# Will this change to a Trainium2 kernel pass its check?

The kernel runs 3 model parts in a row (pythia, gemma, granited) on the 8 cores of one Trainium2 chip. It is written with Tile and Bass and kept as a source tree under src/, which a build step joins into one file. The check builds it, runs it in the instruction-level simulator with the race detector on, and compares the outputs with a reference. The source before the change passes.

## The change

~~~diff
--- a/src/gemma/down.py
+++ b/src/gemma/down.py
@@ -10,7 +10,12 @@
 ORDER = [(r, g, j) for some in (range(6), (6, 7)) for g in range(NG) for r in some for j in range(3)]
 def product(k, t):
     z = k.bank("down", [P, COLS])
-    accumulate(k.nc, z[:], [(k.hid[t, g][:, r, j, :], k.w_down[9 * r + 3 * g + j]) for r, g, j in ORDER])
+    pairs = [(k.hid[t, g][:, r, j, :], k.w_down[9 * r + 3 * g + j]) for r, g, j in ORDER]
+    first = len(ORDER) // 3 if t == 2 else len(ORDER)
+    accumulate(k.nc, z[:], pairs[:first], last=first == len(ORDER))
+    if t == 2:
+        finish(k, 0)
+        accumulate(k.nc, z[:], pairs[first:], first=False)
     my_share(k, t, "z", z[:])
     k.last_part = times(k.nc, k.zg[t % 2][:], z[:], k.g_m2[:])
 def finish(k, t):
@@ -32,10 +37,10 @@
     for t in range(NT):
         product(k, t)
         share(k, t, "z")
-        if t:
+        if t == 0:
+            k.ex_hid.settle()
+        if t > 1:
             finish(k, t - 1)
-        else:
-            k.ex_hid.settle()
         yield
 def finish_last(k):
     finish(k, NT - 1)
--- a/src/gemma/heads.py
+++ b/src/gemma/heads.py
@@ -17,13 +17,13 @@
     for g, engine in enumerate(("dve", "act", "dve")):
         transpose_x(k, 0, (g,), engine)
     input_stats(k, 0)
-def first_pair(k):
+def first_keys(k):
     for g, engine in enumerate(("dve", "act", "dve")):
         transpose_x(k, 1, (g,), engine)
+    run(project_k(k, 0))
+def first_values(k):
     input_stats(k, 1)
     input_scale(k, 0)
-def k_and_v(k):
-    run(project_k(k, 0))
     k.rot0, k.rot1 = rotary_tables(k, 0), rotary_tables(k, 1)
     run(k.rot0, 1)
     run(project_v(k, 0))
--- a/src/schedule.py
+++ b/src/schedule.py
@@ -4,7 +4,7 @@
 from src.gemma import plan as gemma_plan
 from src.gemma.down import down, finish_last, next_rows, store_tile
 from src.gemma.gate_up import later_groups
-from src.gemma.heads import attention, first_pair, first_tile, k_and_v, open_kv, second_pair
+from src.gemma.heads import attention, first_keys, first_tile, first_values, open_kv, second_pair
 from src.gemma.middle import first_group, output_projections
 from src.granited import loads as granited_loads
 from src.granited import plan as granited_plan
@@ -39,10 +39,10 @@
     k.loads.advance()
     open_kv(k)
     first_tile(k)
+    first_keys(k)
     run(parts)
-    first_pair(k)
     k.loads.advance()
-    k_and_v(k)
+    first_values(k)
     p.sums.settle()
     second_pair(k)
     return k
@@ -62,10 +62,10 @@
     run(tiles, 1)
     run(steps, 1)
     k.loads.advance(g.last_part)
-    store_tile(g, 0)
     run(tiles, 1)
     run(steps)
     k.loads.advance(g.last_part)
+    store_tile(g, 0)
     store_tile(g, 1)
     run(tiles)
     k.loads.advance(g.last_part)
~~~

## Review

The change splits the accumulation in product of src/gemma/down.py, moves finish, and reorders schedule.py. What do product, finish, down and the store steps in down.py do, line by line?

~~~text
$ cat -n src/gemma/down.py | sed -n '1,80p'
1	from src.common.base import F32, P
2	from src.common.exchange import open_block, row_halves
3	from src.common.handover import store
4	from src.common.matmul import accumulate
5	from src.common.vector import add_scaled, times
6	from src.gemma.config import COLS, D, NG, NT
7	from src.gemma.consts import row_gain
8	from src.gemma.oproj import my_share, scale, share
9	from src.gemma.plan import allocate_down
10	ORDER = [(r, g, j) for some in (range(6), (6, 7)) for g in range(NG) for r in some for j in range(3)]
11	def product(k, t):
12	    z = k.bank("down", [P, COLS])
13	    accumulate(k.nc, z[:], [(k.hid[t, g][:, r, j, :], k.w_down[9 * r + 3 * g + j]) for r, g, j in ORDER])
14	    my_share(k, t, "z", z[:])
15	    k.last_part = times(k.nc, k.zg[t % 2][:], z[:], k.g_m2[:])
16	def finish(k, t):
17	    add_scaled(k.nc, k.out_mine[t][:], k.zg[t % 2][:], scale(k, t, "z"), k.x1[:, t, :])
18	    rows = k.out_rows[t]
19	    if t:
20	        k.ex_out.root(rows, k.out_mine[t][:], lambda rank: rows[:, rank, :])
21	    else:
22	        k.ex_out.all_gather(row_halves(lambda rank, part: rows[part, rank, :], k.out_mine[t]), rows, 32)
23	def store_tile(k, t):
24	    store(k, k.nc.sync, slice(P * t, P * t + P), slice(0, D), k.out_rows[t][:].rearrange("p r c -> p (r c)"))
25	def next_rows(k):
26	    return k.out_rows[0][0:32].rearrange("p r c -> p (r c)")[:, 0:2048]
27	def down(k):
28	    allocate_down(k)
29	    k.map.free("xs")
30	    k.g_m2 = row_gain(k, k.map.tile("xs", "g_m2", [P, COLS], F32), 1)
31	    k.ex_out = open_block(k, "gemma_out", [k.rows["z"], *k.out_rows], 2 * NT, 6)
32	    for t in range(NT):
33	        product(k, t)
34	        share(k, t, "z")
35	        if t:
36	            finish(k, t - 1)
37	        else:
38	            k.ex_hid.settle()
39	        yield
40	def finish_last(k):
41	    finish(k, NT - 1)
~~~

finish(k, 0) came after share(k, 1); the change moves it inside product(k, 2), past the yield of t = 1. Other work runs at that yield. What does src/schedule.py do between the steps?

~~~text
$ cat -n src/schedule.py | sed -n '1,80p'
1	from src.common.order import run
2	from src.common.relay import Relay
3	from src.gemma import loads as gemma_loads
4	from src.gemma import plan as gemma_plan
5	from src.gemma.down import down, finish_last, next_rows, store_tile
6	from src.gemma.gate_up import later_groups
7	from src.gemma.heads import attention, first_pair, first_tile, k_and_v, open_kv, second_pair
8	from src.gemma.middle import first_group, output_projections
9	from src.granited import loads as granited_loads
10	from src.granited import plan as granited_plan
11	from src.granited.config import LAYERS
12	from src.granited.consts import load_small
13	from src.granited.layers import behind_attention, first_attention, layer, prepare, take_input
14	from src.pythia import loads as pythia_loads
15	from src.pythia import plan as pythia_plan
16	from src.pythia.down import down as pythia_down
17	from src.pythia.head import head
18	from src.pythia.second import second
19	from src.pythia.up import up_beside_attention, up_rest
20	def pythia_stages(program, ins, out):
21	    k = pythia_plan.begin(program, ins, out)
22	    k.loads = pythia_loads.batches(k)
23	    k.loads.advance()
24	    head(k)
25	    second(k)
26	    k.loads.advance()
27	    up_beside_attention(k)
28	    up_rest(k)
29	    return k
30	def pythia_to_gemma(program, p, ins, out):
31	    parts = pythia_down(p)
32	    run(parts, 1)
33	    k = gemma_plan.begin(program, ins, out)
34	    k.loads = gemma_loads.batches(k)
35	    k.loads.advance()
36	    run(parts, 1)
37	    k.x = p.y
38	    gemma_plan.allocate_attention(k)
39	    k.loads.advance()
40	    open_kv(k)
41	    first_tile(k)
42	    run(parts)
43	    first_pair(k)
44	    k.loads.advance()
45	    k_and_v(k)
46	    p.sums.settle()
47	    second_pair(k)
48	    return k
49	def gemma_stages(k):
50	    last = attention(k)
51	    output_projections(k, last)
52	    first_group(k)
53	def gemma_to_granited(program, g, ins, out):
54	    k = granited_plan.begin(program, ins, out)
55	    k.loads, k.keys_relay = granited_loads.batches(k), Relay(k, "keys", ("pe", "dve", "act"))
56	    load_small(k)
57	    later_groups(g)
58	    tiles, steps = down(g), prepare(k)
59	    run(tiles, 1)
60	    k.loads.advance(g.last_part)
61	    run(steps, 1)
62	    run(tiles, 1)
63	    run(steps, 1)
64	    k.loads.advance(g.last_part)
65	    store_tile(g, 0)
66	    run(tiles, 1)
67	    run(steps)
68	    k.loads.advance(g.last_part)
69	    store_tile(g, 1)
70	    run(tiles)
71	    k.loads.advance(g.last_part)
72	    take_input(k, next_rows(g))
73	    k.behind_send[0, "mix"] = [lambda: finish_last(g)]
74	    k.behind_send[0, "x"], k.behind_send[1, "mix"] = [lambda: store_tile(g, 2)], [lambda: store_tile(g, 3)]
75	    behind_attention(k, 0, first_attention(k))
76	    g.ex_out.settle()
77	    return k
78	def schedule(program, ins, outs):
79	    p = pythia_stages(program, ins["pythia"], outs[0])
80	    g = pythia_to_gemma(program, p, ins["gemma"], outs[1])
~~~

The yields of down.py run into schedule.py. What do first_tile, first_pair, k_and_v and second_pair in src/gemma/heads.py do, and which steps does the change reorder?

~~~text
$ cat -n src/gemma/heads.py | sed -n '1,80p'
1	from src.common.base import ACTF, P
2	from src.common.exchange import open_block
3	from src.common.handover import own_columns
4	from src.common.matmul import accumulate, transposed
5	from src.common.order import run
6	from src.common.softmax import exp_rows, masked_shift, scale_rows
7	from src.gemma.config import CAP, COLS, NT, SCORE
8	from src.gemma.consts import make_mask, one_plus
9	from src.gemma.qkv import (
10	    input_scale, input_stats, project_k, project_q, project_v, rotary_tables, rotate_k, transpose_x,
11	)
12	def open_kv(k):
13	    k.ex_kv = open_block(k, "gemma_kv", [*k.k_raw, *k.v], 4, 4)
14	def first_tile(k):
15	    k.nc.scalar.preload_act_table_set("exp_and_others")
16	    one_plus(k, k.ga, k.ga_raw[:])
17	    for g, engine in enumerate(("dve", "act", "dve")):
18	        transpose_x(k, 0, (g,), engine)
19	    input_stats(k, 0)
20	def first_pair(k):
21	    for g, engine in enumerate(("dve", "act", "dve")):
22	        transpose_x(k, 1, (g,), engine)
23	    input_stats(k, 1)
24	    input_scale(k, 0)
25	def k_and_v(k):
26	    run(project_k(k, 0))
27	    k.rot0, k.rot1 = rotary_tables(k, 0), rotary_tables(k, 1)
28	    run(k.rot0, 1)
29	    run(project_v(k, 0))
30	def second_pair(k):
31	    for t in (2, 3):
32	        transpose_x(k, t, (0, 1), "dve")
33	        transpose_x(k, t, (2,), "act")
34	        if t == 2:
35	            run(k.rot0)
36	    input_stats(k, 2)
37	    input_stats(k, 3)
38	    for t in range(NT):
39	        own_columns(k, k.xs[:, t, :], k.x[t], COLS)
40	    k.consts.build("ones_row", "ones32", "ident32")
41	    rotate_k(k, 0)
42	    run(project_k(k, 1))
43	    input_scale(k, 1)
44	    run(project_v(k, 1))
45	    run(k.rot1, 1)
46	def attend(k, t):
47	    nc, first = k.nc, max(t - 2, 0)
48	    keys = list(range(first, t + 1))
49	    n = P * len(keys)
50	    s = k.bank("scores", [P, n])
51	    for u in sorted({j // 2 for j in keys}):
52	        mine = [j for j in keys if j // 2 == u]
53	        lo, hi = mine[0], mine[-1] + 1
54	        cols = slice(P * (lo % 2), P * (lo % 2) + P * (hi - lo))
55	        pairs = [(k.qT[t][:, h, :], k.kT[u][:, h, cols]) for h in range(2)]
56	        accumulate(nc, s[:, P * (lo - first) : P * (hi - first)], pairs)
57	    b = k.att[t % 2]
58	    th, p, st = b["th"][:, 0:n], b["p"][:, 0:n], b["st"]
59	    nc.scalar.activation(out=th, in_=s[:], func=ACTF.Tanh, scale=SCORE)
60	    mask = k.mask[:, 3 - len(keys) :, :].rearrange("p a b -> p (a b)")
61	    masked_shift(nc, th, st[:, 0:1], th, mask, CAP)
62	    exp_rows(nc, p, th, st[:, 0:1], negated=True, total=st[:, 1:2])
63	    scale_rows(nc, p, p, st[:, 2:3], st[:, 1:2])
64	    yield
65	    ps = transposed(k, "probs", [P, len(keys), P], [p[:, P * i : P * i + P] for i in range(len(keys))])
66	    pT = b["pT"][:, 0:n].rearrange("p (a b) -> p a b", b=P)
67	    nc.vector.tensor_copy(pT, ps[:])
68	    yield
69	    mix = k.bank("mix", [P, 2, P])
70	    for h in range(2):
71	        accumulate(nc, mix[:, h, :], [(k.v[j // 2][:, h, j % 2, :], pT[:, i, :]) for i, j in enumerate(keys)])
72	    nc.scalar.copy(k.mix[t][:], mix[:])
73	    k.ex_mix.everyone(k.mixT[t][:], k.mix[t][:], "R p h q -> S p R h q")
74	def attention(k):
75	    k.nc.vector.memset(k.zeros[:], 0.0)
76	    make_mask(k)
77	    q0, q1, q2, q3 = (project_q(k, t) for t in range(NT))
78	    a0, a1, a2, a3 = (attend(k, t) for t in range(NT))
79	    k.ex_mix = open_block(k, "gemma_mix", [*k.mixT, *k.rows.values()], 12, 6)
80	    run(q0)
~~~

schedule.py line 65 runs store_tile(g, 0) after the second tile step; finish(k, 0) would now run in the third. project_k(k, 0) would move ahead of run(parts) and one loads.advance. Hazards: PSUM banks, zg, the order of exchanges. What do my_share, share and scale use?

~~~text
$ cat -n src/gemma/oproj.py | sed -n '1,80p'
1	from src.common.base import P
2	from src.common.matmul import accumulating, transposed
3	from src.common.norms import gain, rstd_pow, square_sum
4	from src.common.vector import add_scaled, times
5	from src.gemma.config import COLS, EPS, ROOT_D
6	MEANS = "yxz"
7	def my_share(k, t, n, values):
8	    i = MEANS.index(n)
9	    square_sum(k.nc, values, k.junk[:, 0 : values.shape[1]], ROOT_D, k.tok[t]["mine"][:, i : i + 1])
10	def share(k, t, n):
11	    nc, i = k.nc, MEANS.index(n)
12	    ps = k.bank("row", [1, P])
13	    nc.tensor.matmul(ps[:], k.tok[t]["mine"][:, i : i + 1], k.consts.ident32[:], start=True, stop=True)
14	    row = k.row[n][32 * t : 32 * t + 1, :]
15	    nc.scalar.copy(row, ps[:])
16	    block = k.ex_out if n == "z" else k.ex_mix
17	    block.everyone(k.rows[n][32 * t : 32 * t + 8, :], row, "R p q -> S (R p) q")
18	def output_projection(k, t):
19	    y = k.bank("y", [P, COLS])
20	    yield from accumulating(k.nc, y[:], [(k.mixT[t][:, i // 2, i % 2, :], k.wo[:, i, :]) for i in range(16)], (7,))
21	    my_share(k, t, "y", y[:])
22	    times(k.nc, k.yg[t][:], y[:], k.g_a2[:])
23	def scale(k, t, n):
24	    nc, eight = k.nc, slice(32 * t, 32 * t + 8)
25	    ps = k.bank("mean_" + n, [P, 1])
26	    nc.tensor.matmul(ps[:], k.rows[n][eight, :], k.consts.ones32[eight, 0:1], start=True, stop=True)
27	    r = k.tok[t]["r"][:, 2 * MEANS.index(n) : 2 * MEANS.index(n) + 2]
28	    nc.vector.tensor_scalar_add(r[:, 0:1], ps[:], EPS)
29	    rstd_pow(k, r[:, 1:2], r[:, 0:1])
30	    return r[:, 1:2]
31	def residual(k, t):
32	    r = scale(k, t, "y")
33	    add_scaled(k.nc, k.x1[:, t, :], k.yg[t][:], r, k.xs[:, t, :])
34	    my_share(k, t, "x", k.x1[:, t, :])
35	def mlp_input(k, t):
36	    nc = k.nc
37	    main = k.x1[:, t, 0:256].rearrange("p (m j) -> p j m", j=2)
38	    rest = k.x1[:, t, 256:288].rearrange("p (m j) -> p j m", j=2)
39	    ps = transposed(k, "x1T", [P, 2, P], [main[:, j, :] for j in range(2)])
40	    ps_rest = transposed(k, "x1T", [16, 2, P], [rest[:, j, :] for j in range(2)])
41	    a, b = k.x1T[t]
42	    for j in range(2):
43	        gain(nc, "dve", a[:, j, :], ps[:, j, :], k.gm[:, j : j + 1])
44	    k.ex_h.everyone(k.h_main[t][:].rearrange("p (R j) q -> p R j q", j=2), a[:], "R p j q -> S p R j q")
45	    for j in range(2):
46	        k.last_x1T = nc.vector.tensor_scalar_mul(b[:, j, :], ps_rest[:, j, :], k.gr[:, j : j + 1])
47	    k.ex_h.everyone(k.h_rest[t][:], b[:], "R i j q -> S (R i) j q")
48	def mlp_scale(k, t):
49	    r = scale(k, t, "x")
50	    gain(k.nc, "dve", k.diag[:], k.consts.ident32[:], r)
51	    yield
52	    ps = k.bank("r2", [P, P])
53	    k.nc.tensor.matmul(ps[:], k.consts.ones32[:], k.diag[:], start=True, stop=True)
54	    k.nc.vector.tensor_copy(k.r2[:, t, :], ps[:])
~~~

Which banks and exchanges do transpose_x, input_stats, input_scale, project_k and project_v use?

~~~text
$ cat -n src/gemma/qkv.py | sed -n '1,80p'
1	from src.common.base import P
2	from src.common.matmul import accumulate, accumulating, transposed
3	from src.common.norms import gain, rstd_pow, square_sum
4	from src.common.vector import rotate, times
5	from src.gemma.config import D, EPS, KD, ROOT_D
6	def input_stats(k, t):
7	    square_sum(k.nc, k.x[t][:, 0:D], k.junk_x[:], ROOT_D, k.sx[:, t : t + 1])
8	def input_scale(k, u):
9	    two = slice(2 * u, 2 * u + 2)
10	    k.nc.gpsimd.tensor_scalar_add(k.sx_eps[:, two], k.sx[:, two], EPS)
11	    rstd_pow(k, k.ra[:, two], k.sx_eps[:, two])
12	def rotary_tables(k, u):
13	    nc = k.nc
14	    for i in range(2):
15	        for t in (2 * u, 2 * u + 1):
16	            gain(nc, "dve", k.rot[:, i, t, :], k.rot_raw[:, i, t, :], k.ra[:, t : t + 1])
17	    yield
18	    ps = transposed(k, "rot", [P, 4, P], [k.rot[:, i, 2 * u + t, :] for i in range(2) for t in range(2)])
19	    cos, sin = (ps[:, 2 * i : 2 * i + 2, :].rearrange("p t q -> p (t q)") for i in range(2))
20	    cols = slice(256 * u, 256 * u + 256)
21	    nc.vector.tensor_copy(k.cs[:, 0, cols], cos)
22	    nc.vector.tensor_copy(k.cs[:, 2, cols], sin)
23	    nc.vector.tensor_scalar_mul(k.cs[:, 1, cols], sin, -1.0)
24	def transpose_x(k, t, groups, engine):
25	    src = k.x[t][:, 0:D].rearrange("p (m k) -> p k m", k=KD)
26	    xT, cols = k.xT[t // 2], slice(P * (t % 2), P * (t % 2) + P)
27	    for g in groups:
28	        ps = transposed(k, "xT", [P, 6, P], [src[:, 6 * g + j, :] for j in range(6)])
29	        six = slice(6 * g, 6 * g + 6)
30	        if engine == "dve":
31	            times(k.nc, xT[:, six, cols], ps[:], k.ga[:, six].unsqueeze(2).to_broadcast([P, 6, P]))
32	            continue
33	        for j in range(6):
34	            gain(k.nc, engine, xT[:, 6 * g + j, cols], ps[:, j, :], k.ga[:, 6 * g + j : 6 * g + j + 1])
35	def project_k(k, u):
36	    ps = k.bank("k", [P, 256])
37	    yield from accumulating(k.nc, ps[:], [(k.wk[:, c, :], k.xT[u][:, c, :]) for c in range(KD)], (8,))
38	    k.nc.vector.tensor_copy(k.k_mine[u][:], ps[:])
39	    k.ex_kv.pair([k.k_raw[u][:, h, :] for h in range(2)], k.k_mine[u][:], k.k_raw[u])
40	def turn(k, out, raw, cols, scratch):
41	    cos, sins = k.cs[:, 0:1, cols].to_broadcast(list(raw.shape)), [k.cs[:, 1 + h, cols] for h in range(2)]
42	    rotate(k.nc.vector, out, raw, cos, sins, [t[:] for t in scratch], lambda t, h: t[:, h, :])
43	def rotate_k(k, u):
44	    turn(k, k.kT[u][:], k.k_raw[u][:], slice(256 * u, 256 * u + 256), k.tmp_k)
45	def project_v(k, u):
46	    ps = k.bank("v", [P, 2, P])
47	    for i in range(2):
48	        accumulate(k.nc, ps[:, i, :], [(k.xT[u][:, c, P * i : P * i + P], k.wv[:, c, :]) for c in range(KD)])
49	        if i == 0:
50	            yield
51	    for i in range(2):
52	        gain(k.nc, "act", k.v_mine[u][:, i, :], ps[:, i, :], k.ra[:, 2 * u + i : 2 * u + i + 1])
53	    k.ex_kv.pair([k.v[u][:, h, :, :] for h in range(2)], k.v_mine[u][:], k.v[u])
54	def project_q(k, t):
55	    ps, cols = k.bank("q", [P, 2, P]), slice(P * (t % 2), P * (t % 2) + P)
56	    for h in range(2):
57	        pairs = [(k.wq[:, c, P * h : P * h + P], k.xT[t // 2][:, c, cols]) for c in range(KD)]
58	        yield from accumulating(k.nc, ps[:, h, :], pairs, (8, 17)[: 2 - h])
59	    raw = k.q_raw[t % 2]
60	    k.nc.scalar.copy(raw[:], ps[:])
61	    turn(k, k.qT[t][:], raw[:], slice(P * t, P * t + P), k.tmp_q)
~~~

Placement is still unseen. Where does src/gemma/plan.py put the attention tiles and the key tiles?

~~~text
$ cat -n src/gemma/plan.py | sed -n '1,80p'
1	from src.common.arena import Map
2	from src.common.base import F32, N_CORES, P
3	from src.common.layer import Layer
4	from src.gemma.config import COLS, D, HD, KD, NG, NT, T
5	def begin(program, ins, out):
6	    k = Layer(program, Map(program.arena, "gemma"), ins, out)
7	    m, k.w_down, k.hid = k.map, [], {}
8	    k.ga_raw = m.tile("first", "ga_raw", [P, KD])
9	    k.g2_raw = m.tile("first", "g2_raw", [1, 2, COLS])
10	    k.gm_raw = m.tile("first", "gm_raw", [P, 2])
11	    k.gr_raw = m.tile("first", "gr_raw", [16, 2])
12	    k.junk = m.tile("first", "junk", [P, COLS])
13	    k.sx, k.sx_eps, k.ra = (m.tile("first", name, [P, NT], F32) for name in ("sx", "sx_eps", "ra"))
14	    k.ga = m.tile("first", "ga", [P, KD], F32)
15	    k.xs = m.tile("xs", "xs", [P, NT, COLS])
16	    k.wq = m.tile("w_qkv", "wq", [P, KD, HD])
17	    k.wk = m.tile("w_qkv", "wk", [P, KD, P])
18	    k.wv = m.tile("w_qkv", "wv", [P, KD, P])
19	    k.wo = m.tile("wo", "wo", [P, 16, COLS])
20	    k.w_rest = {name: m.tile("wr", f"{name}_rest", [P, 2, k.ins[name].shape[1]]) for name in ("w_gate", "w_up")}
21	    k.w_all = {(name, 0): m.tile("w0", f"{name}0", [P, 16, 384]) for name in ("w_gate", "w_up")}
22	    return k
23	def allocate_attention(k):
24	    m = k.map
25	    k.xT = [m.tile(name, name, [P, KD, 256]) for name in ("xT0", "xT1")]
26	    k.k_raw = m.tiles("qkv", "k_raw", 2, [P, 2, 256])
27	    k.v = m.tiles("qkv", "v", 2, [P, 2, 2, P])
28	    k.kT = m.tiles("qkv", "kT", 2, [P, 2, 256])
29	    k.rot_raw = m.tile("qkv", "rot_raw", [P, 2, NT, P])
30	    k.cs = m.tile("qkv", "cs", [P, 3, T])
31	    k.rot = m.tile("qkv", "rot", [P, 2, NT, P])
32	    k.tmp_k = m.tiles("qkv", "tmp_k", 2, [P, 2, 256])
33	    k.tmp_q = m.tiles("qkv", "tmp_q", 2, [P, 2, P])
34	    k.q_raw = m.tiles("qkv", "q_raw", 2, [P, 2, P])
35	    k.k_mine = m.tiles("q", "k_mine", 2, [P, 256])
36	    k.v_mine = m.tiles("q", "v_mine", 2, [P, 2, P])
37	    k.qT = m.tiles("q", "qT", NT, [P, 2, P])
38	    k.mix = m.tiles("q", "mix", NT, [P, 2, P])
39	    k.mixT = m.tiles("mixT", "mixT", NT, [P, N_CORES, 2, P])
40	    k.junk_x = m.tile("att", "junk_x", [P, D])
41	    k.mask = m.tile("low", "mask", [P, 3, P])
42	    k.att = [
43	        {
44	            "th": m.tile("att", f"th{i}", [P, 384], F32),
45	            "p": m.tile("att", f"p{i}", [P, 384]),
46	            "pT": m.tile("att", f"pT{i}", [P, 384]),
47	            "st": m.tile("low", f"st{i}", [P, 8], F32),
48	        }
49	        for i in range(2)
50	    ]
51	    k.row = {n: m.tile("low", f"row_{n}", [P, P], F32) for n in "yx"}
52	    k.rows = {n: m.tile("low", f"rows_{n}", [P, P], F32) for n in "yx"}
53	    k.zeros = m.tile("low", "zeros", [P, 256])
54	def allocate_mlp(k):
55	    m = k.map
56	    k.g_a2 = m.tile("low", "g_a2", [P, COLS], F32)
57	    k.yg = m.tiles("w2", "yg", NT, [P, COLS], F32)
58	    k.h_main = m.tiles("h2", "h_main", NT, [P, 16, P])
59	    k.h_rest = m.tiles("h2", "h_rest", NT, [P, 2, P])
60	    k.tok = [
61	        {
62	            "mine": m.tile("tok", f"mine{t}", [P, 8], F32),
63	            "r": m.tile("tok", f"r{t}", [P, 8], F32),
64	        }
65	        for t in range(NT)
66	    ]
67	    k.x1 = m.tile("x1", "x1", [P, NT, COLS])
68	    k.x1T = [(m.tile("x1T", f"x1T{t}", [P, 2, P]), m.tile("x1T", f"x1r{t}", [16, 2, P])) for t in range(NT)]
69	    k.r2 = m.tile("mlp", "r2", [P, NT, P], F32)
70	    k.diag = m.tile("low", "diag", [P, P], F32)
71	    gate = m.tile("mlp", "gate", [P, 3, P], F32)
72	    gelu, up = m.tiles("mlp", "gelu", 2, [P, 3, P]), m.tiles("mlp", "up", 1, [P, 3, P])
73	    up.append(m.tile("low", "up1", [P, 3, P]))
74	    k.gu = [{"gate": gate, "gelu": gelu[i], "up": up[i]} for i in range(2)]
75	    k.hid_mine = m.tiles("mlp", "hid_mine", 3, [P, 3, P])
76	def allocate_hidden(k, tiles):
77	    for t in tiles:
78	        for g in range(NG):
79	            k.hid[t, g] = k.map.tile(f"hid{t}", f"hid{t}{g}", [P, N_CORES, 3, P])
80	def allocate_down(k):
~~~

qkv.py: project_k copies its bank into k.k_mine and sends k_mine into k_raw by ex_kv. k_mine lies in region q and k_raw in region qkv. How does Map in src/common/arena.py place and free regions?

~~~text
$ cat -n src/common/arena.py | sed -n '1,80p'
1	from src.common.base import BF16, BYTES, F32
2	from src.common.plan import ALIGN, BANKS, REGIONS, check
3	BANK_BYTES = 2048
4	def tile_bytes(shape, dtype):
5	    size = BYTES[dtype]
6	    for n in shape[1:]:
7	        size *= n
8	    return (size + ALIGN - 1) // ALIGN * ALIGN
9	def by_slice(steps, tiles):
10	    return [(tile, i) for (a, b), tile in zip(steps, tiles) for i in range(b - a)]
11	class Arena:
12	    def __init__(self, sbuf, psum):
13	        check()
14	        self.sbuf, self.psum, self.made = sbuf, psum, 0
15	    def bank(self, n, shape, dtype=F32, name="ps"):
16	        self.made += 1
17	        return self.psum.tile(list(shape), dtype, name=f"{name}_{self.made}", offset=n * BANK_BYTES)
18	class Map:
19	    def __init__(self, arena, layer):
20	        self.arena, self.regions, self.banks = arena, REGIONS[layer], BANKS.get(layer, {})
21	        self.used, self.turns = dict.fromkeys(self.regions, 0), {}
22	        self.calls = dict.fromkeys(self.banks, 0)
23	    def _reserve(self, region, name, size):
24	        start, room = self.regions[region]
25	        at = self.used[region]
26	        assert at + size <= room, (region, name, at, size, room)
27	        self.used[region] = at + size
28	        return start + at
29	    def tile(self, region, name, shape, dtype=BF16):
30	        at = self._reserve(region, name, tile_bytes(shape, dtype))
31	        return self.arena.sbuf.tile(list(shape), dtype, name=name, offset=at)
32	    def tiles(self, region, name, n, shape, dtype=BF16):
33	        return [self.tile(region, f"{name}{i}", shape, dtype) for i in range(n)]
34	    def turn(self, region, name, shape, dtype=BF16, n=2):
35	        size = tile_bytes(shape, dtype)
36	        if (region, name) not in self.turns:
37	            self.turns[region, name] = [self._reserve(region, name, n * size), size, 0]
38	        at, room, count = ring = self.turns[region, name]
39	        assert size <= room, (region, name, size, room)
40	        ring[2] += 1
41	        return self.arena.sbuf.tile(list(shape), dtype, name=name, offset=at + count % n * room)
42	    def free(self, *regions):
43	        for region in regions:
44	            self.used[region] = 0
45	            for key in [k for k in self.turns if k[0] == region]:
46	                del self.turns[key]
47	    def bank(self, use, shape, dtype=F32):
48	        banks = self.banks[use]
49	        n = banks[self.calls[use] % len(banks)]
50	        self.calls[use] += 1
51	        return self.arena.bank(n, shape, dtype, use)
~~~

How does src/common/exchange.py count and order its sends, waits and slots, now that ex_kv.pair would run before the last step of pythia_down?

~~~text
$ cat -n src/common/exchange.py | sed -n '1,80p'
1	import concourse.bass as bass
2	from src.common.base import GROUP, N_CORES
3	from src.common.routes import BY_XOR, TO_ROOT, arms, engines, route
4	RING = 59
5	class Exchange:
6	    def __init__(self, tc):
7	        self.tc, self.blocks = tc, []
8	def open_block(k, name, outs, arrivals, lanes):
9	    blocks = k.exchange.blocks
10	    blocks.append(Block(k.exchange.tc, name, outs, arrivals, lanes, first=not blocks))
11	    return blocks[-1]
12	class Block:
13	    def __init__(self, tc, name, outs, arrivals, lanes, first):
14	        self.tc = tc
15	        n = RING if first else arrivals + lanes
16	        self.block = tc.collective(replica_groups=GROUP, shared_outs=[o[:] for o in outs], sems=n, stream=name)
17	        self.cc = self.block.__enter__()
18	        slots = list(self.cc.sems)[n - arrivals - lanes :]
19	        self.arrivals, self.lanes = slots[:arrivals], slots[arrivals:]
20	        self.unread = []
21	        self.expected = {}
22	    def arrival(self):
23	        sem = self.arrivals.pop(0)
24	        self.expected[id(sem)] = 0
25	        return sem
26	    def landed(self, sem, acquire):
27	        return self.cc.wait_inc(sem, self.expected.pop(id(sem)), acquire=[a[:] for a in acquire])
28	    def _lane(self):
29	        lane = self.lanes.pop(0)
30	        self.lanes.append(lane)
31	        while any(u[0] is lane for u in self.unread):
32	            self.settle_oldest()
33	        return lane
34	    def settle_oldest(self):
35	        lane = self.unread[0][0]
36	        mine = [u for u in self.unread if u[0] is lane]
37	        self.unread = [u for u in self.unread if u[0] is not lane]
38	        count = sum(u[1] for u in mine)
39	        sources = [source for u in mine for source in u[2]]
40	        self.cc.wait_inc(lane, count, acquire_for_writing=sources, block_collective=True)
41	    def settle(self, keep=0):
42	        while len(self.unread) > keep:
43	            self.settle_oldest()
44	    def release(self, tile):
45	        while any(source.tensor.name == tile[:].tensor.name for u in self.unread for source in u[2]):
46	            self.settle_oldest()
47	    def _sent(self, lane, count, sources):
48	        if self.block is not None:
49	            self.block.__exit__(None, None, None)
50	            self.block = None
51	        self.unread.append((lane, count, sources))
52	    def broadcast(self, dst, src, to=None, **pattern):
53	        arrived, lane = to or self.arrivals.pop(0), self._lane()
54	        inc = self.cc.remote_dma_broadcast_einops(dst, src, remote_sem=arrived, local_sem=lane, **pattern)
55	        self._sent(lane, self.tc.nc.gpsimd.remote_dma_broadcast_local_sem_inc, [src])
56	        if to is None:
57	            self.cc.wait_inc(arrived, inc, acquire=[dst])
58	        else:
59	            self.expected[id(to)] += inc
60	    def everyone(self, dst, src, pattern):
61	        self.broadcast(dst, src, repeat=pattern)
62	    def direct(self, sends, landing, packets=None):
63	        arrived, lane = self.arrivals.pop(0), self._lane()
64	        due, sent = [], set()
65	        for rank, chip in arms(self.tc):
66	            due = due or arriving(sends, chip)
67	            mine = [(route(chip[rank], chip[to], mask), chip[to], dst, src) for to, mask, dst, src in sends(rank, chip)]
68	            self.cc.remote_dma_fused([transfer(*one, arrived, packets) for one in mine], local_sem=lane)
69	            sent.add(sum(engines(mask) for mask, *_ in mine))
70	            if len(set(due)) > 1 and due[rank]:
71	                self.cc.wait_inc(arrived, due[rank], acquire=[landing[:]])
72	        (count,) = sent
73	        self._sent(lane, count, [src for *_, src in mine])
74	        if len(set(due)) == 1:
75	            self.cc.wait_inc(arrived, due[0], acquire=[landing[:]])
76	    def to_mate(self, dst, src, landing):
77	        self.direct(lambda rank, chip: [(rank ^ 1, None, dst(rank), src(rank))], landing)
78	    def pair(self, slots, src, landing):
79	        two = lambda rank: ((rank ^ 1, 0x00FF), (rank, 0xFF00))
80	        self.direct(lambda rank, chip: [(to, mask, slots[rank & 1], src) for to, mask in two(rank)], landing)
~~~

What does the last step of pythia_down in src/pythia/down.py do, and which banks, exchanges and frees stand in that file?

~~~text
$ cat -n src/pythia/down.py | sed -n '1,80p'
1	from src.common.base import N_CORES, P
2	from src.common.matmul import accumulate
3	from src.common.relay import Relay, bank_pipeline
4	from src.pythia.attention import owns_rest
5	from src.pythia.config import CW, NF, NT
6	from src.pythia.sums import add_and_share, last_residual, open_sums, residuals, store_rows, sum_last
7	def down_matmuls(k, ps, i, c0, w):
8	    nc = k.nc
9	    ts, cs = slice(i * P, (i + 1) * P), slice(c0, c0 + w)
10	    pairs = [(k.mixT[:, j, ts], k.w_o[j][:, cs]) for j in range(2)]
11	    pairs += [(k.hid[f][:, ts], k.w_down[f][:, cs]) for f in range(NF)]
12	    accumulate(nc, ps, pairs[:-1], last=False)
13	    for arm in nc.tensor.switch_core_id(n=128):
14	        if owns_rest(arm.logical % N_CORES, i):
15	            accumulate(nc, ps, [(k.mixR[:, ts], k.w_o[2][:, cs])], first=False, last=False)
16	    return accumulate(nc, ps, pairs[-1:], first=False)
17	def down_group(k, n, g, part):
18	    chunks = [(a, CW) for a in range(0, g.n * CW, CW)]
19	    if g is k.groups[-1]:
20	        a, w = chunks.pop()
21	        chunks += [(a, w // 2), (a + w // 2, w // 2)]
22	    banks = [k.bank("down", [P, CW]) for _ in range(2)]
23	    steps = [
24	        (
25	            lambda ps, a=a, w=w: down_matmuls(k, ps[:, 0:w], g.i, g.c0 + a, w), "act",
26	            lambda ps, a=a, w=w: k.nc.scalar.copy(part[:, a : a + w], ps[:, 0:w]), [part] * (a == chunks[-1][0]),
27	        )
28	        for a, w in chunks
29	    ]
30	    bank_pipeline(k.down_relay, f"down{n}", steps, banks, [*k.w_down, *k.w_o, k.mixT, k.mixR, *k.hid])
31	def down(k):
32	    k.down_relay = Relay(k, "down", ("pe", "act"))
33	    k.rest_block.settle()
34	    open_sums(k)
35	    residuals(k)
36	    last_residual(k)
37	    yield
38	    parts = []
39	    for n, g in enumerate(k.groups):
40	        region = f"part{min(n, NT - 1) % 2}"
41	        if n in (2, 3):
42	            k.sums.release(parts[n - 2])
43	            k.map.free(region)
44	        parts.append(k.map.tile(region, f"parts{n}", [P, g.n * CW]))
45	        down_group(k, n, g, parts[n])
46	        g.sums.send(parts[n])
47	        if n:
48	            add_and_share(k, k.groups[n - 1])
49	        if n > 1:
50	            store_rows(k, n - 2)
51	    yield
52	    sum_last(k)
53	    store_rows(k, NT - 1)
~~~

The last step of pythia_down is sum_last and store_rows. Does accumulate in src/common/matmul.py take first and last, and how does it set start and stop?

~~~text
$ cat -n src/common/matmul.py | sed -n '1,60p'
1	from src.common.base import BF16, P
2	def accumulate(nc, out, pairs, first=True, last=True, **how):
3	    pairs = list(pairs)
4	    for n, (stationary, moving) in enumerate(pairs):
5	        ins = nc.tensor.matmul(
6	            out, stationary, moving, start=first and n == 0, stop=last and n == len(pairs) - 1, **how
7	        )
8	    return ins
9	def accumulating(nc, out, pairs, pauses=()):
10	    pairs = list(pairs)
11	    for n, (stationary, moving) in enumerate(pairs):
12	        nc.tensor.matmul(out, stationary, moving, start=n == 0, stop=n == len(pairs) - 1)
13	        if n in pauses:
14	            yield
15	def blockwise(nc, out, stationary, moving, first, last):
16	    return nc.tensor.matmul(out, stationary, moving, start=first, stop=last, skip_group_check=True)
17	def transposes(nc, outs, sources, ident):
18	    for out, source in zip(outs, sources, strict=True):
19	        ins = nc.tensor.transpose(out, source, ident)
20	    return ins
21	def transposed(k, use, shape, sources, ident=None):
22	    ps = k.bank(use, shape, BF16)
23	    transposes(k.nc, [ps[:, i, :] for i in range(shape[1])], sources, k.consts.ident[:] if ident is None else ident)
24	    return ps
25	def rows_to_columns(k, ps, rows, square):
26	    for i in range(rows.shape[1]):
27	        k.nc.tensor.matmul(ps[:, i, :], rows[:, i, :], k.consts.ident[square, square], start=True, stop=True)
28	def row_to_all(k, ps, row):
29	    k.nc.tensor.matmul(ps, k.consts.ones_row[:], row, start=True, stop=True)
30	def copy(nc, engine, out, source):
31	    return nc.vector.tensor_copy(out, source) if engine == "dve" else nc.scalar.copy(out, source)
32	def keep_warm(k, zeros, n, cols=512):
33	    ps = k.bank("warm", [P, cols])
34	    for _ in range(n):
35	        k.nc.tensor.matmul(ps[:], zeros[:, 0:P], zeros[:, 0:cols], start=True, stop=True)
~~~

In accumulate, first and last exist. Which offsets do the regions q, qkv and xT0 have in src/common/plan.py, and which PSUM banks do k, xT, down, mean_z and row have?

~~~text
$ cat -n src/common/plan.py | sed -n '1,80p'
1	SBUF_BYTES = 212480
2	ALIGN = 32
3	def stack(at, **sizes):
4	    out = {}
5	    for name, size in sizes.items():
6	        assert size % ALIGN == 0, (name, size)
7	        out[name] = (at, size)
8	        at += size
9	    assert at <= SBUF_BYTES, (out, at)
10	    return out
11	REGIONS = {
12	    "shared": stack(210688, shared=1792),
13	    "pythia": {
14	        **stack(0, wup=51200, hmT=20480, head=89600),
15	        **stack(161280, att=28960, hid=10240, mix=3072, early=4480, late=2656),
16	        **stack(0, res=10560, part0=5120),
17	        **stack(16384, y=20480),
18	        **stack(64512, part1=5120, spare=4096),
19	        **stack(94720, dn=66560, recv=20480, sum=7680),
20	    },
21	    "gemma": {
22	        **stack(36864, w_qkv=18432, xT0=9216, xT1=9216, wo=9216, wr=9216, w0=24576, qkv=18432, mixT=16384, q=8192),
23	        **stack(184320, low=5920, att=12384),
24	        **stack(0, hid3=18432, hid0=18432, hid2=18432, hid1=18432),
25	        **stack(116736, h2=18432, w1=24576, w2=24576),
26	        **stack(190240, x1T=4096, mlp=8288, tok=928, first=2176, xs=2304, x1=2656),
27	        **stack(135168, down1=8064),
28	        **stack(159744, out=18432),
29	        **stack(82944, mine=5632),
30	    },
31	    "granited": {
32	        **stack(116736, kv_raw=4096, kv=4096, s0=8192, small=2048),
33	        **stack(143360, s1=8192, s2=8192),
34	        **stack(18432, s3=8192, s4=8192),
35	        **stack(55296, s5=8192, s6=8192),
36	        **stack(36864, s7=8192, s8=8192),
37	        **stack(73728, s9=8192),
38	        **stack(92160, s10=8192, s11=8192, s12=8192),
39	        **stack(135168, s13=8192),
40	        **stack(0, act=6144, xm=2048, gain=2048, recv2=3968, xt=1024),
41	        **stack(178176, recv=6144, const=18304),
42	        **stack(184320, gain_rows=4096),
43	        **stack(82944, rows=4096),
44	    },
45	}
46	LIVE = (
47	    "pythia: wup hmT head att hid mix early late",
48	    "pythia: wup hmT dn att hid mix early late",
49	    "pythia: res part0 y part1 spare dn recv sum hid mix late, gemma: w_qkv wo wr first",
50	    "pythia: res part0 y part1 spare recv sum late, gemma: w_qkv first xT0 wo wr w0 qkv mixT q att xs",
51	    "pythia: y, gemma: w_qkv first xT0 xT1 wo wr w0 qkv mixT q low att xs",
52	    "gemma: wo wr w0 h2 mixT low x1T mlp tok first xs x1 w2",
53	    "gemma: hid3 hid0 hid2 hid1 wo wr w0 h2 w1 w2 low x1T mlp tok first xs x1, shared: shared",
54	    "gemma: hid0 hid1 hid2 hid3 wo w0 down1 out mine tok first xs x1, granited: kv_raw kv s0 small s1 s2 const recv",
55	    "gemma: hid1 hid2 hid3 wo w0 down1 out mine tok first xs x1, granited: kv_raw kv s0 small s1 s2 s3 s4 const recv",
56	    "gemma: hid2 hid3 wo w0 down1 out mine tok first xs x1, granited: kv_raw kv s0 small s1 s2 s3 s4 s5 s6 const recv",
57	    "gemma: hid3 wo w0 down1 out mine tok first xs x1,"
58	    "granited: kv_raw kv s0 small s1 s2 s3 s4 s5 s6 s7 s8 const recv",
59	    "gemma: out mine tok first xs x1, granited: kv_raw kv s0 small s1 s2 s3 s4 s5 s6 s7 s8 s9 s10 s11 s12 s13 const"
60	    " recv act xm gain recv2 xt, shared: shared",
61	)
62	BANKS = {
63	    "pythia": {
64	        "warm": (3,), "ga": (6,), "rot": (2,), "norm": (4, 5, 6, 7), "norm3": (6, 7, 6), "qkv": (0, 1, 2, 3, 4, 5),
65	        "qkt": (0, 1, 5, 6), "scores": (2,), "probs": (3,), "values": (7,), "mix": (6,), "bup": (6,),
66	        "up": (4, 5, 0, 1), "down": (0, 1, 2, 3), "sums": (4, 5),
67	    },
68	    "gemma": {
69	        "xT": (0, 1, 6), "k": (2,), "v": (3,), "rot": (7,), "q": (4, 5), "scores": (6,), "probs": (1,), "mix": (7,),
70	        "gain": (7, 2), "warm": (4, 5, 5, 5), "row": (1,), "y": (2, 3), "mean_y": (0,), "mean_x": (6,), "x1T": (0, 7),
71	        "r2": (6,), "unit": (4, 5, 2, 3), "unit_relay": (2, 3, 4, 5, 0, 1), "down": (6, 7), "mean_z": (0,),
72	    },
73	    "granited": {"s": (6,), "kt": (5, 0), "mm": (1, 2, 3), "small": (4,)},
74	}
75	def check():
76	    for line in LIVE:
77	        used = []
78	        for part in line.split(","):
79	            layer, names = part.strip().split(":")
80	            used += [(*REGIONS[layer][name], f"{layer} {name}") for name in names.split()]
~~~

plan.py gave k bank 2, down banks 0 to 3 for pythia, mean_z bank 0. Bank 2 of k served pythia down in a relay. How does Relay or bank_pipeline in src/common/relay.py free its banks?

~~~text
$ cat -n src/common/relay.py | sed -n '1,80p'
1	from contextlib import contextmanager
2	class Relay:
3	    def __init__(self, k, name, engines):
4	        nc = k.nc
5	        self.tc = k.tc
6	        self.queues = {"pe": nc.tensor, "dve": nc.vector, "act": nc.scalar}
7	        self.sems = {e: k.tc.alloc_semaphore(f"{name}_{e}") for e in engines}
8	    @contextmanager
9	    def section(self, name):
10	        self.counts, self.done = dict.fromkeys(self.sems, 0), {}
11	        with self.tc.tile_critical(name=name, done=self.done):
12	            yield self
13	            for engine in self.sems:
14	                if self.counts[engine]:
15	                    self.finished((self.sems[engine], self.counts[engine]), [])
16	    def signal(self, engine, ins):
17	        ins.then_inc(self.sems[engine], 1)
18	        self.counts[engine] += 1
19	        return self.sems[engine], self.counts[engine]
20	    def wait(self, engine, mark):
21	        self.queues[engine].wait_ge(*mark)
22	    def finished(self, mark, tiles):
23	        self.done.setdefault(mark, []).extend(t[:] for t in tiles)
24	def bank_pipeline(relay, name, steps, banks, read, emptied_read=()):
25	    out = []
26	    with relay.section(name):
27	        for n, (fill, engine, empty, tiles) in enumerate(steps):
28	            ps = banks[n % len(banks)]
29	            if n >= len(banks):
30	                relay.wait("pe", out[n - len(banks)])
31	            full = relay.signal("pe", fill(ps))
32	            relay.wait(engine, full)
33	            out.append(relay.signal(engine, empty(ps)))
34	            relay.finished(out[-1], tiles)
35	        for n in range(max(0, len(steps) - len(banks)), len(steps)):
36	            relay.finished(out[n], [banks[n % len(banks)]])
37	        relay.finished(full, read)
38	        relay.finished(out[-1], emptied_read)
~~~

relay.py lines 35 to 38 list banks and read tiles as done. The lines read give no hazard. Does the check of the changed kernel agree?

## Verdict

1. The change sends the keys before sum_last, and puts finish(g, 0) inside product(g, 2), with store_tile(g, 0) after it.
2. Memory: region q (151552 to 159744) ends below recv (161280); k_mine and k_raw lie on dn, whose readers relay.py line 37 lists as done. xT0 ends at 64512, where part1 begins. xT1 lies on part1 and spare, but second_pair still follows p.sums.settle.
3. Banks: k has 2, released by relay.py line 36; sums has 4 and 5. project_k needs no input_scale.
4. zg[0] is read by finish(g, 0) before times in product(g, 2) writes it, as a tile dependency.
5. The split group keeps start on pair 0 and stop on pair 71; mean_z is in bank 0, the group in bank 6, since down alternates 6 and 7.
6. ex_out sends keep their order: share 0, share 1, gather 0, share 2. Blocks open in the same order, so slots are unchanged. store_tile(g, 0) still follows its gather.
7. Open: the internals of tc.collective, for a sums send after the kv block has closed, were not read. This likely holds. This weighs most; the result is likely a pass.

Forecast: passes.

## The check

~~~text
tile_stack_pythia_gemma_granited.py: 50 modules, 2482 lines
Relative error of output 0 in the simulator: 3.905e-03
Relative error of output 1 in the simulator: 6.765e-03
Relative error of output 2 in the simulator: 7.908e-03
1 passed
~~~

## What the pass rests on

The run passed, with relative error 6.765e-03 on output 1, so the forecast held. By down.py, finish(k, 0) reads zg[0] and product(k, 2) rewrites it through times. Does the result change if finish(k, 0) only moves behind that write, with the sends of ex_out in the same order?

The change rests on finish(k, 0) being traced before times in product(k, 2): both use k.zg[0], since 2 % 2 is 0. In the changed source the read of zg[0] is traced ahead of that write. With finish(k, 0) moved behind times and still ahead of share(k, 2), add_scaled reads the gained product of token tile 2 with the scale and residual of tile 0. All accesses stay ordered and written, so the kernel should build and run, and output 1 should differ in rows 0 to 127.

~~~diff
--- a/src/gemma/down.py
+++ b/src/gemma/down.py
@@ -14,10 +14,11 @@
     first = len(ORDER) // 3 if t == 2 else len(ORDER)
     accumulate(k.nc, z[:], pairs[:first], last=first == len(ORDER))
     if t == 2:
-        finish(k, 0)
         accumulate(k.nc, z[:], pairs[first:], first=False)
     my_share(k, t, "z", z[:])
     k.last_part = times(k.nc, k.zg[t % 2][:], z[:], k.g_m2[:])
+    if t == 2:
+        finish(k, 0)
 def finish(k, t):
     add_scaled(k.nc, k.out_mine[t][:], k.zg[t % 2][:], scale(k, t, "z"), k.x1[:, t, :])
     rows = k.out_rows[t]
~~~

Wrong values are likely: the build and the simulator should finish without a race or a deadlock, the relative error of output 1 should rise far above 6.765e-03, and output 0 should stay at 3.905e-03.

~~~text
tile_stack_pythia_gemma_granited.py: 50 modules, 2483 lines
Relative error of output 0 in the simulator: 3.905e-03
Relative error of output 1 in the simulator: 3.439e-01
Relative error of output 2 in the simulator: 6.521e-01
E   AssertionError: relative error 3.438601e-01 > 2e-2 in output 1
E   assert 0.34386009400150025 < 0.02
1 failed
~~~

## Why

In src/gemma/down.py, zg is indexed by t % 2, so token tiles 0 and 2 share zg[0]. The changed product(k, 2) calls finish(k, 0) between the two parts of its accumulation, still ahead of the times that rewrites zg[0]; add_scaled therefore reads the product of tile 0. The changed kernel passed, with 6.765e-03 on output 1. With finish(k, 0) moved behind that times, output 1 failed at 3.439e-01, and output 2 rose from 7.908e-03 to 6.521e-01. No run isolates the earlier key projection, the split accumulation or the later store_tile(g, 0). In these runs, the kernel held where finish(k, 0) was traced before the times of tile 2, and gave wrong values where it was traced after it.

Read before the verdict: src/gemma/down.py:1-80, src/schedule.py:1-80, src/gemma/heads.py:1-80, src/gemma/oproj.py:1-80, src/gemma/qkv.py:1-80, src/gemma/plan.py:1-80, src/common/arena.py:1-80, src/common/exchange.py:1-80, src/pythia/down.py:1-80, src/common/matmul.py:1-60, src/common/plan.py:1-80, src/common/relay.py:1-80.
